# Will this change to a Trainium2 kernel pass its check?

The kernel runs 3 model parts in a row (siglip, confl, internlm) on the 8 cores of one Trainium2 chip. It is written with Tile and Bass and kept as a source tree under src/, which a build step joins into one file. The check builds it, runs it in the instruction-level simulator with the race detector on, and compares the outputs with a reference. The source before the change passes.

## The change

~~~diff
--- a/src/common/exchange.py
+++ b/src/common/exchange.py
@@ -31,6 +31,20 @@
                 )
             if r == 0:
                 self.cc.wait_inc(sem, sum(t.peer_dma_mask.bit_count() for t in to), acquire=[every])
+    def neighbours(self, recv, send):
+        sem = self._sem()
+        for arm in self.tc.SwitchCoreId([mybir.EngineType.Pool], n=128):
+            r, came = arm.logical % 8, 0
+            for side, peer in enumerate((r - 1, r + 1)):
+                if peer in range(8):
+                    to, back = (get_cc_xor_peer_info(arm.logical - r + s, r ^ peer, node_id_4=arm.node_id_4) for s in (r, peer))
+                    self.cc.remote_dma(
+                        recv[:, 1 - side, :], send[:, side, :], remote_sem=sem, pid=to.peer_pid, routing_id=to.peer_routing_id, dma_engine_mask=to.peer_dma_mask
+                    )
+                    came += back.peer_dma_mask.bit_count()
+                else:
+                    self.tc.nc.gpsimd.memset(recv[:, side, :], 0.0)
+            self.cc.wait_inc(sem, came, acquire=[recv])
     def on_first(self, queue, body):
         engines = {"sync": [mybir.EngineType.SP], "scalar": [mybir.EngineType.Activation, mybir.EngineType.SP]}[queue]
         for arm in self.tc.SwitchCoreId(engines, n=128):
--- a/src/common/stream.py
+++ b/src/common/stream.py
@@ -12,12 +12,12 @@
     def whole(self, *items, queue="sync"):
         for tile, src in items:
             self.load(tile, [(tile[:], src)], queue)
-    def rows(self, rows, parts):
+    def rows(self, rows, parts, queue="sync"):
         at, items = 0, []
         for vec, n, w in parts:
             items.append((rows[at : at + n, 0:w], vec.rearrange("(a b) -> a b", b=w)))
             at += n
-        self.load(rows, items)
+        self.load(rows, items, queue)
     def sent(self, *tiles):
         sync = self.tc.nc.sync
         sync.clobber_nop([sync.lower_ap(t[:]) for t in tiles])
--- a/src/confl/load.py
+++ b/src/confl/load.py
@@ -6,11 +6,11 @@
 OP = mybir.AluOpType
 def rows(e):
     s, i = e.cf, e.ins
-    e.stream.rows(s.rows, [(i["confl_" + n][:], 8, 128) for n in VEC])
+    e.stream.load(s.rows3, [(s.rows3[0:120, :], i["confl_taps"].rearrange("j (k p) -> (j k) p", p=128))], "gpsimd")
+    e.stream.rows(s.rows, [(i["confl_" + n][:], 8, 128) for n in VEC], "gpsimd")
     e.nc.gpsimd.memset(s.rows2[:], 0.0)
-    e.stream.rows(s.rows2, [(i["confl_" + n][:], r, 128) for n, r in VEC2])
-    e.stream.load(s.rows3, [(s.rows3[0:120, :], i["confl_taps"].rearrange("j (k p) -> (j k) p", p=128))])
-    e.stream.load(s.cst, [(s.cst[:, n, :, :], i["confl_" + c].rearrange("(t p) f -> p t f", p=128)) for n, c in enumerate(("cos", "sin"))])
+    e.stream.rows(s.rows2, [(i["confl_" + n][:], r, 128) for n, r in VEC2], "gpsimd")
+    e.stream.load(s.cst, [(s.cst[:, n, :, :], i["confl_" + c].rearrange("(t p) f -> p t f", p=128)) for n, c in enumerate(("cos", "sin"))], "gpsimd")
 def vectors(e):
     nc, s = e.nc, e.cf
     consts.columns(e, 7, s.cols, s.rows, 128)
--- a/src/confl/plan.py
+++ b/src/confl/plan.py
@@ -1,5 +1,5 @@
 from src.common.arena import ACT, BF, CONST, F32, MID, W_A, W_B, W_C
-from src.confl.config import K, W, WW
+from src.confl.config import K, PAD, W, WW
 PLAN = {
     "rows": (MID + 8448, [128, 128], BF),
     "rows2": (MID + 11776, [128, 128], BF),
@@ -38,8 +38,8 @@
     "cb": (ACT + 51456, [128, K, W], BF),
     **{f"send{i}": (ACT + 27648 + 3072 * i, [128, 8, 192 if i < 2 else 128], BF) for i in range(3)},
     **{f"recv{i}": (ACT + 36864 + 3072 * i, [128, 8, 192 if i < 2 else 128], BF) for i in range(3)},
-    "hs": (ACT + 20480, [128, K, 14], F32),
-    "halo": (ACT + 22528, [128, 10, K, 14], F32),
+    "hs": (ACT + 20480, [128, 2, K, PAD], F32),
+    "halo": (ACT + 22528, [128, 2, K, PAD], F32),
     "qraw": (ACT + 27648, [128, 2, 512], BF),
     "k": (ACT + 29696, [128, 512], BF),
     "q0": (ACT + 30720, [128, 512], BF),
--- a/src/confl/proj.py
+++ b/src/confl/proj.py
@@ -1,4 +1,4 @@
-from concourse import bass, mybir
+from concourse import mybir
 from src.common import norm, proj
 from src.confl.config import COL2, K, PAD, W, WW
 from src.confl.ffn import vec
@@ -6,12 +6,9 @@
 def window(e):
     nc, s = e.nc, e.cf
     bo = vec(s, "b_o")
-    pid = e.pid_pool
     nc.gpsimd.tensor_tensor(s.xw[:, :, PAD : PAD + W], s.xf[:], norm.spread(bo, W), OP.add)
-    left = s.halo[:, bass.ds(pid, 1), :, PAD : 2 * PAD].rearrange("p a k t -> p (a k) t")
-    right = s.halo[:, bass.ds(pid + 2, 1), :, 0:PAD].rearrange("p a k t -> p (a k) t")
-    nc.gpsimd.tensor_tensor(s.xw[:, :, 0:PAD], left, norm.spread(bo, PAD), OP.add)
-    nc.gpsimd.tensor_tensor(s.xw[:, :, PAD + W : WW], right, norm.spread(bo, PAD), OP.add)
+    nc.gpsimd.tensor_tensor(s.xw[:, :, 0:PAD], s.halo[:, 0, :, :], norm.spread(bo, PAD), OP.add)
+    nc.gpsimd.tensor_tensor(s.xw[:, :, PAD + W : WW], s.halo[:, 1, :, :], norm.spread(bo, PAD), OP.add)
 def project(e):
     s = e.cf
     used = {"src": [s.mixr, s.mixT], "x": [s.xw], "cols": [s.cols2], "out": [s.xa], "copy": [s.xaw]}
--- a/src/confl/qkv.py
+++ b/src/confl/qkv.py
@@ -6,11 +6,9 @@
 OP, AF = mybir.AluOpType, mybir.ActivationFunctionType
 def halo(e):
     nc, s = e.nc, e.cf
-    nc.gpsimd.tensor_copy(s.hs[:, :, 0:PAD], s.xf[:, :, 0:PAD])
-    nc.gpsimd.tensor_copy(s.hs[:, :, PAD : 2 * PAD], s.xf[:, :, W - PAD : W])
-    nc.gpsimd.memset(s.halo[:, 0, :, :], 0.0)
-    nc.gpsimd.memset(s.halo[:, 9, :, :], 0.0)
-    e.X.gather(s.halo[:, 1:9, :, :].rearrange("p r k t -> p r (k t)"), s.hs[:].rearrange("p k t -> p (k t)"))
+    nc.gpsimd.tensor_copy(s.hs[:, 0, :, :], s.xf[:, :, 0:PAD])
+    nc.gpsimd.tensor_copy(s.hs[:, 1, :, :], s.xf[:, :, W - PAD : W])
+    e.X.neighbours(*(x[:].rearrange("p s k t -> p s (k t)") for x in (s.halo, s.hs)))
 def prepare(e):
     s, c = e.cf, COL["b_a"]
     q, k, v = (s.cols2[:, COL2[n] : COL2[n] + 1] for n in ("b_q", "b_k", "b_vln"))
--- a/src/internlm/load.py
+++ b/src/internlm/load.py
@@ -1,7 +1,7 @@
 from src.common import consts
 from src.common.stream import blocks
 def rows(e):
-    e.stream.rows(e.il.rows, [(e.ins["internlm_g_a"][:], 16, 128)])
+    e.stream.rows(e.il.rows, [(e.ins["internlm_g_a"][:], 16, 128)], "gpsimd")
 def vectors(e):
     consts.columns(e, 3, e.il.cols, e.il.rows, 16)
 def angles(e):
--- a/src/schedule.py
+++ b/src/schedule.py
@@ -11,10 +11,10 @@
     e.pid_pool = e.nc.gpsimd.partition_id()
     sg_load.weights(e)
     cf_load.weights_ffn1(e, "up")
+    consts.edges(e)
+    sg_ffn.bias(e)
     cf_load.rows(e)
     il_load.rows(e)
-    consts.edges(e)
-    sg_ffn.bias(e)
     sg_attn.attention(e)
     sg_ffn.prepare(e)
     sg_proj.residual_in(e)
@@ -54,7 +54,7 @@
     cf_qkv.halo(e)
     cache.turn_keys(e, range(7, 10), by_act=True, fill=2)
     cf_load.diagonals(e, range(5, 8))
-    e.stream.sent(e.cf.h0, e.cf.h1, e.cf.hs)
+    e.stream.sent(e.cf.h0, e.cf.h1)
     cf_load.weights_pw1(e, 0)
     cf_load.weights_pw1(e, 1)
     cf_qkv.qkv(e)
--- a/src/siglip/attn.py
+++ b/src/siglip/attn.py
@@ -36,7 +36,6 @@
             return values
 def attention(e):
     nc, s = e.nc, e.sg
-    nc.gpsimd.memset(s.v[:, :, :, DH : DH + 1], 1.0)
     q, k = [s.q0[:], s.q1[:]], [s.k0[:], s.k1[:]]
     fill = Fill(e)
     def send(h, n):
--- a/src/siglip/load.py
+++ b/src/siglip/load.py
@@ -1,7 +1,7 @@
 from concourse import bass, mybir
 from src.common.order import table
 from src.common.stream import blocks
-from src.siglip.config import FF, K, LEFT
+from src.siglip.config import DH, FF, K, LEFT
 AF = mybir.ActivationFunctionType
 def first(e):
     s, i, x = e.sg, e.ins, e.ins["siglip_x"]
@@ -11,6 +11,7 @@
     e.stream.load(s.wqkv, [(s.wqkv[:, j, :, :], i["siglip_w_" + n].rearrange("(p j) f -> p j f", j=K)) for j, n in enumerate("qkv")])
     e.nc.gpsimd.memset(s.rows[32:64, :], 0.0)
     e.nc.gpsimd.memset(s.rowsu[:], 0.0)
+    e.nc.gpsimd.memset(s.v[:, :, :, DH : DH + 1], 1.0)
     for t in (s.q0, s.q1, s.k0, s.k1):
         e.nc.vector.memset(t[:], 0.0)
     full = [(i["siglip_" + n][:], 9, 128) for n in ("b_o", "g_m", "b_m", "b_down", "b_v")]
~~~

## Review

The diff adds a neighbours method to src/common/exchange.py that replaces the gather for the halo and uses its own count and semaphore. This read is to find out how the existing gather takes its semaphore, who increments it and what its wait acquires.

~~~text
$ cat -n src/common/exchange.py | sed -n '1,70p'
1	from concourse import mybir
2	from concourse.replica_groups import get_cc_xor_peer_info
3	class Exchange:
4	    def __init__(self, tc, cc):
5	        self.tc, self.cc, self.used, self.credits = tc, cc, 0, {}
6	    def _sem(self):
7	        self.used += 1
8	        return self.cc.sems[self.used - 1]
9	    def gather(self, every, mine, hold=False):
10	        self.sent(every, mine)(hold)
11	    def sent(self, every, mine):
12	        sem = self._sem()
13	        inc = self.cc.remote_dma_broadcast_einops(every, mine, remote_sem=sem, repeat="R p f -> S p R f")
14	        return lambda hold=False: self.cc.wait_inc(sem, inc, acquire=[every], block_collective=hold)
15	    def scatter(self, recv, send):
16	        self.scattered(recv, send)()
17	    def scattered(self, recv, send):
18	        sem = self._sem()
19	        inc = self.cc.remote_dma_broadcast_einops(
20	            recv.rearrange("p r f -> p (r f)"), send.rearrange("p s f -> p (s f)"), remote_sem=sem, rearrange="R p (S f) -> S p (R f)", sizes={"S": 8}
21	        )
22	        return lambda hold=False: self.cc.wait_inc(sem, inc, acquire=[recv], block_collective=hold)
23	    def to_first(self, every, mine, senders=8):
24	        sem = self._sem()
25	        for arm in self.tc.SwitchCoreId([mybir.EngineType.Pool], n=128):
26	            r = arm.logical % 8
27	            to = [get_cc_xor_peer_info(arm.logical - r + s, s, node_id_4=arm.node_id_4) for s in range(senders)]
28	            if r < senders:
29	                self.cc.remote_dma(
30	                    every[:, r, :], mine, remote_sem=sem, pid=to[r].peer_pid, routing_id=to[r].peer_routing_id, dma_engine_mask=to[r].peer_dma_mask
31	                )
32	            if r == 0:
33	                self.cc.wait_inc(sem, sum(t.peer_dma_mask.bit_count() for t in to), acquire=[every])
34	    def on_first(self, queue, body):
35	        engines = {"sync": [mybir.EngineType.SP], "scalar": [mybir.EngineType.Activation, mybir.EngineType.SP]}[queue]
36	        for arm in self.tc.SwitchCoreId(engines, n=128):
37	            if arm.logical % 8 == 0:
38	                body()
39	    def grant(self, name, *buffers):
40	        sem = self._sem()
41	        signal = self.cc.remote_sem_update_broadcast(sem, release=[b[:] for b in buffers])
42	        self.credits[name] = (sem, signal.ins.remote_sem_inc())
43	    def grant_pieces(self, recv):
44	        for i, piece in enumerate(recv):
45	            self.grant(f"recv{i}", piece)
46	    def claim(self, name):
47	        if name in self.credits:
48	            self.cc.wait_inc(*self.credits.pop(name), block_collective=True)
49	    def centred(self, halls, rall, h, rs):
50	        self.claim("hall")
51	        for every, mine in zip(halls, h):
52	            self.gather(every[:], mine[:].rearrange("p k t -> p (k t)"))
53	        return self.sent(rall[:], rs)
~~~

The gather takes the next semaphore of cc.sems and waits for the increments of all broadcasters with acquire on the destination, so the old halo wait spoke for all ranks and neighbours speaks for adjacent ranks. The diff moves calls in src/schedule.py; this read asks what runs before and after cf_qkv.halo, and what lies around the moved loads.

~~~text
$ cat -n src/schedule.py | sed -n '1,80p'
1	from src.common import consts
2	from src.common.order import keep_warm
3	from src.confl import attn as cf_attn, conv, ffn as cf_ffn, last, load as cf_load, out as cf_out, proj as cf_proj, qkv as cf_qkv
4	from src.internlm import attn as il_attn, cache, load as il_load, out as il_out, qkv as il_qkv
5	from src.siglip import attn as sg_attn, ffn as sg_ffn, load as sg_load, proj as sg_proj, qkv as sg_qkv
6	def siglip(e):
7	    sg_load.first(e)
8	    e.pid_dve = e.nc.vector.partition_id()
9	    keep_warm(e, 5, 18)
10	    sg_qkv.head(e)
11	    e.pid_pool = e.nc.gpsimd.partition_id()
12	    sg_load.weights(e)
13	    cf_load.weights_ffn1(e, "up")
14	    cf_load.rows(e)
15	    il_load.rows(e)
16	    consts.edges(e)
17	    sg_ffn.bias(e)
18	    sg_attn.attention(e)
19	    sg_ffn.prepare(e)
20	    sg_proj.residual_in(e)
21	    keep_warm(e, 4, 3)
22	    e.stream.sent(e.sg.mixs)
23	    cf_load.weights_ffn1(e, "down")
24	    cache.load_keys(e, range(0, 4))
25	    sg_proj.project(e)
26	    sg_ffn.left(e)
27	    cf_load.vectors(e)
28	    il_load.vectors(e)
29	    cf_load.diagonals(e, range(0, 2))
30	    e.stream.sent(e.sg.h0, e.sg.h1)
31	    cf_load.weights_qkv(e)
32	    cache.load_values(e, range(0, 2))
33	    cache.load_keys(e, range(4, 7))
34	    sg_ffn.up(e)
35	    sg_ffn.down(e)
36	    cf_ffn.prepare(e, "f1", e.cf.f1up, 5)
37	    cf_load.rotary(e)
38	    sg_ffn.total(e)
39	def confl(e):
40	    cf_ffn.norm_first(e)
41	    cf_load.diagonals(e, range(2, 5))
42	    cache.turn_keys(e, range(0, 4), by_act=True, fill=2)
43	    e.stream.sent(e.cf.h0, e.cf.h1, e.c.rs)
44	    cf_load.weights_out(e)
45	    il_load.angles(e)
46	    cache.load_keys(e, range(10, 13))
47	    cf_ffn.first(e)
48	    cf_qkv.prepare(e)
49	    cache.turn_keys(e, range(4, 7), by_act=True)
50	    e.stream.sent(e.cf.send2)
51	    cache.load_keys(e, range(7, 10))
52	    cf_ffn.total(e)
53	    cf_qkv.normed(e)
54	    cf_qkv.halo(e)
55	    cache.turn_keys(e, range(7, 10), by_act=True, fill=2)
56	    cf_load.diagonals(e, range(5, 8))
57	    e.stream.sent(e.cf.h0, e.cf.h1, e.cf.hs)
58	    cf_load.weights_pw1(e, 0)
59	    cf_load.weights_pw1(e, 1)
60	    cf_qkv.qkv(e)
61	    arrived = cf_attn.attention(e)
62	    cf_proj.window(e)
63	    conv.bias(e)
64	    sg_ffn.turned(e)
65	    cache.turn_keys(e, (11, 10))
66	    keep_warm(e, 3, 4)
67	    arrived(hold=True)
68	    sg_ffn.send(e)
69	    cf_proj.project(e)
70	    e.stream.sent(e.cf.mixs)
71	    cf_load.weights_pw2(e, 0)
72	    cf_load.weights_pw2(e, 1)
73	    cache.load_keys(e, range(13, 16))
74	    cf_load.weights_ffn2(e)
75	    sg_ffn.store(e)
76	    cf_qkv.release(e)
77	    conv.gate(e)
78	    il_load.weights_qkv(e)
79	    conv.taps(e)
80	    conv.finish(e)
~~~

The lines show cf_ffn.total and cf_qkv.normed before halo and cf_qkv.qkv, attention and window after it, with sent on h0, h1 and hs at line 57. This read of src/confl/qkv.py, the module of the changed halo, asks what collectives stand around the halo send and what release grants.

~~~text
$ cat -n src/confl/qkv.py | sed -n '1,75p'
1	from concourse import mybir
2	from src.common import fold, norm
3	from src.common.order import aps, banks, busy, sems
4	from src.confl.config import COL, COL2, K, PAD, SCALE, W
5	from src.confl.ffn import vec
6	OP, AF = mybir.AluOpType, mybir.ActivationFunctionType
7	def halo(e):
8	    nc, s = e.nc, e.cf
9	    nc.gpsimd.tensor_copy(s.hs[:, :, 0:PAD], s.xf[:, :, 0:PAD])
10	    nc.gpsimd.tensor_copy(s.hs[:, :, PAD : 2 * PAD], s.xf[:, :, W - PAD : W])
11	    nc.gpsimd.memset(s.halo[:, 0, :, :], 0.0)
12	    nc.gpsimd.memset(s.halo[:, 9, :, :], 0.0)
13	    e.X.gather(s.halo[:, 1:9, :, :].rearrange("p r k t -> p r (k t)"), s.hs[:].rearrange("p k t -> p (k t)"))
14	def prepare(e):
15	    s, c = e.cf, COL["b_a"]
16	    q, k, v = (s.cols2[:, COL2[n] : COL2[n] + 1] for n in ("b_q", "b_k", "b_vln"))
17	    spans = [(0, 128, q, SCALE, q), (128, 128, k, 1.0, k), (256, 128, v, 1.0, None)]
18	    fold.fold(e, s.wqkv, K, spans, vec(s, "g_a"), s.b16[:, c : c + 8], 5, {"b16": s.b16, "gain": s.cols, "out": s.cols2})
19	def normed(e):
20	    s = e.cf
21	    norm.center(e, s.xf, s.xm, K, W, 1, s.h, s.sq[:, :, 0:W], [1, 2], {"x": [s.xf, s.xm], "sq": s.sq}, AF.Exp, 5)
22	    e.X.centred(s.hall, s.rall, s.h, e.c.rs[:, 0:W])()
23	    e.nc.gpsimd.memset(s.q0[64:128, :], 0.0)
24	    e.nc.gpsimd.memset(s.q1[0:64, :], 0.0)
25	def qkv(e):
26	    nc, s, A = e.nc, e.cf, e.A
27	    pe, dv, ac = sems(e, "pe", "dv", "ac")
28	    order = ((1, "b_k", 1.0, s.qraw[:, 1, :]), (0, "b_q", SCALE, s.qraw[:, 0, :]), (2, "b_vln", 1.0, s.vT[:]))
29	    done = {
30	        (pe, 5): aps(s.wqkv, s.hall0, s.hall1, e.c.rotT, s.qraw) + banks(e, 3, 4, 5, 6, 7), (pe, 6): aps(e.c.ones_b) + banks(e, 2), (ac, 3): aps(s.qraw, s.vT, s.cols2) + banks(e, 3, 4, 5),
31	        (dv, 5): aps(s.k), (dv, 8): aps(s.q0), (dv, 9): aps(s.q1), (dv, 10): aps(s.rall, s.qraw, s.t1, s.t2, s.cos, s.sin) + banks(e, 3, 4, 5, 6, 7),
32	    }
33	    with e.tc.tile_critical(done=done):
34	        for half, hall in enumerate(s.hall):
35	            for n, (i, _, _, _) in enumerate(order):
36	                for k in range(4):
37	                    lhsT = s.wqkv[:, 4 * half + k, i * 128 : (i + 1) * 128]
38	                    op = nc.tensor.matmul(A.f32(3 + n, 8, 64), lhsT=lhsT, rhs=hall[:, :, k * 64 : (k + 1) * 64], start=half + k == 0, stop=half * k == 3)
39	                if half:
40	                    op.then_inc(pe, 1)
41	        def scaled(n, count):
42	            i, b, scale, out = order[n]
43	            nc.vector.wait_ge(pe, n + 1)
44	            nc.vector.tensor_tensor(A.f32(3 + n, 8, 64), A.f32(3 + n, 8, 64), s.rall[:], OP.mult).then_inc(dv, 1)
45	            nc.scalar.wait_ge(dv, count)
46	            nc.scalar.activation(out, A.f32(3 + n, 512), AF.Identity, bias=s.cols2[:, COL2[b] : COL2[b] + 1], scale=scale).then_inc(ac, 1)
47	        scaled(0, 1)
48	        scaled(1, 2)
49	        for n in range(2):
50	            i = 1 - n
51	            nc.tensor.wait_ge(ac, n + 1)
52	            nc.tensor.matmul(A.f32(6 + n, 512), lhsT=e.c.rotT[:], rhs=s.qraw[:, i, :], start=True, stop=True).then_inc(pe, 1)
53	            nc.vector.wait_ge(ac, n + 1)
54	            nc.vector.tensor_tensor(s.t1[:, i, :], s.qraw[:, i, :], s.cos[:], OP.mult).then_inc(dv, 1)
55	            nc.vector.wait_ge(pe, 4 + n)
56	            nc.vector.tensor_tensor(s.t2[:, i, :], A.f32(6 + n, 512), s.sin[:], OP.mult).then_inc(dv, 1)
57	            nc.vector.wait_ge(dv, 3 * n + 4)
58	            for rows, out in ((slice(0, 64), s.q0), (slice(64, 128), s.q1)) if n else ((slice(0, 128), s.k),):
59	                nc.vector.tensor_tensor(out[rows, :], s.t1[rows, i, :], s.t2[rows, i, :], OP.add).then_inc(dv, 1)
60	        scaled(2, 10)
61	        busy(e, 2, 7).then_inc(pe, 1)
62	def release(e):
63	    e.X.grant("hall", e.cf.hall0, e.cf.hall1, e.cf.rall)
~~~

The diff gives new shapes to hs and halo in src/confl/plan.py. This read asks which tiles of that plan share the bytes at ACT + 20480 and ACT + 22528.

~~~text
$ cat -n src/confl/plan.py | sed -n '1,75p'
1	from src.common.arena import ACT, BF, CONST, F32, MID, W_A, W_B, W_C
2	from src.confl.config import K, W, WW
3	PLAN = {
4	    "rows": (MID + 8448, [128, 128], BF),
5	    "rows2": (MID + 11776, [128, 128], BF),
6	    "bpw": (CONST + 768, [128, 16], F32),
7	    "rows3": (MID + 8704, [128, 128], BF),
8	    "cst": (MID + 8960, [128, 2, 4, 32], BF),
9	    "rep": (MID + 9472, [128, 2, 4, 128], BF),
10	    "cols": (CONST + 2432, [128, 128], F32),
11	    "cols2": (CONST + 2944, [128, 36], F32),
12	    "b16": (CONST + 5664, [128, 128], BF),
13	    "taps": (CONST + 3104, [128, 120], F32),
14	    "cos": (CONST + 3584, [128, 512], BF),
15	    "sin": (CONST + 4608, [128, 512], BF),
16	    "f1up": (W_B, [128, K, 512], BF),
17	    "f1down": (W_B + 8192, [128, 4, 1024], BF),
18	    "wqkv": (W_C, [128, K, 384], BF),
19	    "wo": (W_C + 6144, [128, K, 1024], BF),
20	    "pw1a": (W_A + 16384, [128, 4, 2048], BF),
21	    "pw1b": (W_A + 32768, [128, 4, 2048], BF),
22	    "pw2a": (W_B, [128, 4, 1024], BF),
23	    "pw2b": (W_B + 8192, [128, 4, 1024], BF),
24	    "f2up": (W_C, [128, K, 512], BF),
25	    "f2down": (W_C + 8192, [128, 4, 1024], BF),
26	    **{f"diag{k}": (MID + 3840 * k, [128, 15, 128], BF) for k in range(8)},
27	    "xf": (ACT, [128, K, W], F32),
28	    "xb": (ACT + 2048, [128, K, W], F32),
29	    "cen": (ACT + 4096, [128, K, WW], F32),
30	    "sq": (ACT + 6592, [128, K, WW], BF),
31	    "h0": (ACT + 7840, [128, 4, W], BF),
32	    "h1": (ACT + 8352, [128, 4, W], BF),
33	    "hall0": (ACT + 9216, [128, 8, 4 * W], BF),
34	    "hall1": (ACT + 13312, [128, 8, 4 * W], BF),
35	    **{f"hid{m}": (ACT + 22528 + 1024 * m, [128, 512], BF) for m in range(4)},
36	    "rall": (ACT + 18432, [128, 8, W], F32),
37	    "xm": (ACT + 50432, [128, K, W], BF),
38	    "cb": (ACT + 51456, [128, K, W], BF),
39	    **{f"send{i}": (ACT + 27648 + 3072 * i, [128, 8, 192 if i < 2 else 128], BF) for i in range(3)},
40	    **{f"recv{i}": (ACT + 36864 + 3072 * i, [128, 8, 192 if i < 2 else 128], BF) for i in range(3)},
41	    "hs": (ACT + 20480, [128, K, 14], F32),
42	    "halo": (ACT + 22528, [128, 10, K, 14], F32),
43	    "qraw": (ACT + 27648, [128, 2, 512], BF),
44	    "k": (ACT + 29696, [128, 512], BF),
45	    "q0": (ACT + 30720, [128, 512], BF),
46	    "q1": (ACT + 48416, [128, 512], BF),
47	    "t1": (ACT + 31744, [128, 2, 512], BF),
48	    "t2": (ACT + 36864, [128, 2, 512], BF),
49	    "v": (ACT + 40960, [128, 4, 2, 65], BF),
50	    "P": (ACT + 9216, [128, 5, 512], BF),
51	    "small": (ACT + 20928, [128, 64], F32),
52	    "PT": (ACT + 31744, [128, 2, 4, 526], BF),
53	    "mixs": (ACT + 42016, [78, 8, 128], BF),
54	    "vT": (ACT + 44064, [128, 512], BF),
55	    "mixr": (ACT + 45088, [78, 8, 128], BF),
56	    "mixT": (ACT + 21184, [128, K, WW], BF),
57	    "xw": (ACT + 31744, [128, K, WW], F32),
58	    "xa": (ACT + 34240, [128, K, WW], F32),
59	    "sig": (ACT + 36736, [128, K, WW], F32),
60	    **{f"u{g}": (ACT + 39232 + 640 * g, [128, 4, WW], BF) for g in range(2)},
61	    "cv": (ACT + 27648, [128, K, W], F32),
62	    **{f"us{i}": (ACT + 40480 + 512 * i, [128, 4, W], BF) for i in range(2)},
63	    "xaw": (ACT + 22528, [128, K, WW], BF),
64	    **{f"hw{i}": (ACT + 25024 + 640 * i, [128, 4, WW + 1], BF) for i in range(2)},
65	    "recvx": (W_B, [128, 8, 64], F32),
66	    "recvz": (W_B + 2048, [128, 8, 128], BF),
67	    "xs": (MID + 2048, [128, 8, 64], F32),
68	    "sendz": (MID + 4096, [128, 8, 128], BF),
69	    **{f"hidz{m}": (MID + 6144 + 256 * m, [128, 128], BF) for m in range(4)},
70	    "xz": (MID + 7168, [128, K, 16], F32),
71	    "cenz": (MID + 7680, [128, K, 16], F32),
72	    "cgz": (MID + 29696, [128, K, 16], F32),
73	    "sqz": (MID + 30208, [128, K, 16], BF),
74	    "yz": (MID + 30464, [128, K, 16], BF),
75	    "xmz": (ACT + 46080, [128, K, 16], BF),
~~~

In src/confl/plan.py hid0 covers ACT + 22528 to 23552 and the old slots 1 to 8 began at ACT + 22976, so the new remote writes hit bytes on which the old halo itself had just a local memset (slot 0), and which hid0 also covers; release grants the hall. The diff also moves a memset of e.sg.v; this read of src/siglip/plan.py asks what shares v's bytes and ACT + 22528.

~~~text
$ cat -n src/siglip/plan.py | sed -n '1,55p'
1	from src.common.arena import ACT, BF, CONST, F32, KT, MID, W_A
2	from src.siglip.config import FF, K, LEFT, W
3	PLAN = {
4	    "rows": (KT + 27648, [128, 128], BF),
5	    "cols": (CONST + 1824, [128, 49], F32),
6	    "rowsu": (KT + 31648, [6, 128], BF),
7	    "up": (CONST + 2048, [128, 6], F32),
8	    "b16": (CONST + 5920, [128, 9], BF),
9	    "wqkv": (W_A, [128, 3, K, 144], BF),
10	    "wo": (W_A + 7776, [128, K, 1152], BF),
11	    "wup": (W_A + 28512, [128, K, FF], BF),
12	    "wdown": (W_A + 37728, [128, 4, 1152], BF),
13	    "wupx": (KT + 27904, [128, K, 2 * LEFT], BF),
14	    "wdownx": (MID + 23040, [LEFT, 2, 1152], BF),
15	    **{f"xin{t}": (KT + 2304 * t, [128, 1152], BF) for t in range(4)},
16	    "xn": (KT + 9216, [128, 4, 1152], BF),
17	    "hT": (KT + 18432, [128, K, 512], BF),
18	    **{n: (ACT + 27648 + 1024 * i, [128, 512], BF) for i, n in enumerate(("q0", "q1", "k0", "k1"))},
19	    "v": (ACT + 31744, [128, 4, 2, 73], BF),
20	    "P": (KT + 9216, [128, 5, 512], BF),
21	    "PT": (ACT + 36000, [128, 2, 4, 512], BF),
22	    "small": (ACT + 51584, [128, 64], F32),
23	    "top": (ACT + 51840, [128, 16], F32),
24	    "mixs": (ACT + 44512, [64, 8, 144], BF),
25	    "mixr": (ACT + 46816, [64, 8, 144], BF),
26	    "xo": (ACT + 49120, [64, 1152], BF),
27	    "mixT": (ACT, [128, K, W], BF),
28	    "ga16": (ACT + 51424, [128, 2, K], BF),
29	    "ga": (ACT + 51488, [128, 2, K], F32),
30	    "x1": (ACT + 1152, [128, K, W], F32),
31	    "xb": (ACT + 3456, [128, K, W], F32),
32	    "rall": (ACT + 5760, [128, 8, W], F32),
33	    "sq": (ACT + 8064, [128, K, W], BF),
34	    "hall0": (ACT + 9216, [128, 8, 4 * W], BF),
35	    "hall1": (ACT + 13312, [128, 8, 5 * W], BF),
36	    "h0": (ACT + 18432, [128, 4, W], BF),
37	    "h1": (ACT + 18944, [128, 5, W], BF),
38	    **{f"hid{m}": (ACT + 19584 + 1024 * m, [128, 512], BF) for m in range(4)},
39	    "hidx": (ACT + 23680, [LEFT, 2, W], BF),
40	    "xm": (ACT + 24704, [128, K, W], BF),
41	    **{f"send{i}": (ACT + 27648 + 3072 * i, [128, 8, 192], BF) for i in range(3)},
42	    **{f"recv{i}": (ACT + 36864 + 3072 * i, [128, 8, 192], BF) for i in range(3)},
43	    "yT": (ACT + 47264, [128, K, W], BF),
44	    "yn": (ACT + 49280, [128, 576], BF),
45	    "yall": (ACT + 9216, [128, 8, 576], BF),
46	}
47	ARRIVALS = ("mixr", "hall0", "hall1", "rall", "recv0", "recv1", "recv2", "yall")
~~~

The confl plan places vectors rows at MID offsets and the diff puts their loads on the gpsimd queue, drops hs from sent and changes Stream.rows. This read of src/common/stream.py asks how load and sent order a queue.

~~~text
$ cat -n src/common/stream.py | sed -n '1,40p'
1	RINGS = {"sync": 16, "scalar": 2, "gpsimd": 2}
2	class Stream:
3	    def __init__(self, tc):
4	        self.tc, self.turn = tc, dict.fromkeys(RINGS, 0)
5	        self.ring = {q: [tc.alloc_semaphore(f"load_{q}{i}") for i in range(n)] for q, n in RINGS.items()}
6	    def load(self, tile, parts, queue="sync"):
7	        sem = self.ring[queue][self.turn[queue] % RINGS[queue]]
8	        self.turn[queue] += 1
9	        with self.tc.tile_critical(done={(sem, 16 * len(parts)): [tile[:]]}):
10	            for out, src in parts:
11	                getattr(self.tc.nc, queue).dma_start(out=out, in_=src).then_inc(sem, 16)
12	    def whole(self, *items, queue="sync"):
13	        for tile, src in items:
14	            self.load(tile, [(tile[:], src)], queue)
15	    def rows(self, rows, parts):
16	        at, items = 0, []
17	        for vec, n, w in parts:
18	            items.append((rows[at : at + n, 0:w], vec.rearrange("(a b) -> a b", b=w)))
19	            at += n
20	        self.load(rows, items)
21	    def sent(self, *tiles):
22	        sync = self.tc.nc.sync
23	        sync.clobber_nop([sync.lower_ap(t[:]) for t in tiles])
24	    def came(self, *tiles):
25	        sync = self.tc.nc.sync
26	        sync.keepalive_nop([sync.lower_ap(t[:]) for t in tiles])
27	def blocks(ap):
28	    return ap.rearrange("(k p) f -> p k f", p=128)
~~~

Siglip v lies at ACT + 31744 just past q0 to k1, and the gpsimd ring has 2 semaphores against 16 on sync. Hazards: semaphore reuse on gpsimd, bytes of hs after the dropped sent, remote writes at ACT + 22528, and partial arms. This grep asks where the library defines the calls involved.

~~~text
$ grep -rnE 'def (SwitchCoreId|remote_dma|wait_inc|tile_critical|clobber_nop|_?switch_core_id|get_cc_xor_peer_info|remote_dma_broadcast_einops)\b|class \w*Switch\w*|class CoreId\w*|clear_sem|sem_clear|reuse' lib/concourse
(library or docs, not printed)
~~~

The plans show halo, hs and v at ACT offsets, and the gpsimd ring is in Stream. This grep over src asks which other loads or tiles use the gpsimd queue, which tiles lie at ACT + 19000 to 23999 or 31000 to 32999, and where hs and ARRIVALS are used.

~~~text
$ grep -rnE 'gpsimd"|ACT \+ (19|20|21|22|23|31|32)[0-9]{3}\b|ARRIVALS|\.hs\b|SwitchCoreId|wait_inc|MID \+ (7|8|9|10|11|12)[0-9]{3}\b' src
src/main.py:6:from src.confl.plan import ARRIVALS as CF_ARRIVALS, PLAN as CF_PLAN
src/main.py:8:from src.internlm.plan import ARRIVALS as IL_ARRIVALS, PLAN as IL_PLAN
src/main.py:11:from src.siglip.plan import ARRIVALS as SG_ARRIVALS, PLAN as SG_PLAN
src/main.py:25:        layers = ((self.sg, SG_ARRIVALS), (self.cf, CF_ARRIVALS), (self.il, IL_ARRIVALS))
src/schedule.py:57:    e.stream.sent(e.cf.h0, e.cf.h1, e.cf.hs)
src/internlm/plan.py:4:    "rows": (MID + 11520, [128, 128], BF),
src/internlm/plan.py:33:ARRIVALS = ("mall", "yall")
src/common/stream.py:1:RINGS = {"sync": 16, "scalar": 2, "gpsimd": 2}
src/common/consts.py:36:    e.stream.whole((e.c.edge, e.nc.inline_tensor(table, name="edges")[bass.ds(e.pid_pool, 1), :].to_broadcast([128, 2])), queue="gpsimd")
src/common/exchange.py:14:        return lambda hold=False: self.cc.wait_inc(sem, inc, acquire=[every], block_collective=hold)
src/common/exchange.py:22:        return lambda hold=False: self.cc.wait_inc(sem, inc, acquire=[recv], block_collective=hold)
src/common/exchange.py:25:        for arm in self.tc.SwitchCoreId([mybir.EngineType.Pool], n=128):
src/common/exchange.py:33:                self.cc.wait_inc(sem, sum(t.peer_dma_mask.bit_count() for t in to), acquire=[every])
src/common/exchange.py:36:        for arm in self.tc.SwitchCoreId(engines, n=128):
src/common/exchange.py:48:            self.cc.wait_inc(*self.credits.pop(name), block_collective=True)
src/confl/plan.py:4:    "rows": (MID + 8448, [128, 128], BF),
src/confl/plan.py:5:    "rows2": (MID + 11776, [128, 128], BF),
src/confl/plan.py:7:    "rows3": (MID + 8704, [128, 128], BF),
src/confl/plan.py:8:    "cst": (MID + 8960, [128, 2, 4, 32], BF),
src/confl/plan.py:9:    "rep": (MID + 9472, [128, 2, 4, 128], BF),
src/confl/plan.py:35:    **{f"hid{m}": (ACT + 22528 + 1024 * m, [128, 512], BF) for m in range(4)},
src/confl/plan.py:41:    "hs": (ACT + 20480, [128, K, 14], F32),
src/confl/plan.py:42:    "halo": (ACT + 22528, [128, 10, K, 14], F32),
src/confl/plan.py:47:    "t1": (ACT + 31744, [128, 2, 512], BF),
src/confl/plan.py:51:    "small": (ACT + 20928, [128, 64], F32),
src/confl/plan.py:52:    "PT": (ACT + 31744, [128, 2, 4, 526], BF),
src/confl/plan.py:56:    "mixT": (ACT + 21184, [128, K, WW], BF),
src/confl/plan.py:57:    "xw": (ACT + 31744, [128, K, WW], F32),
src/confl/plan.py:63:    "xaw": (ACT + 22528, [128, K, WW], BF),
src/confl/plan.py:70:    "xz": (MID + 7168, [128, K, 16], F32),
src/confl/plan.py:71:    "cenz": (MID + 7680, [128, K, 16], F32),
src/confl/plan.py:80:    "yall": (MID + 8192, [128, 8, 512], BF),
src/confl/plan.py:82:ARRIVALS = ("mixr", "hall0", "hall1", "rall", "recv0", "recv1", "recv2", "recvx", "recvz", "halo", "zall", "yall")
src/confl/qkv.py:9:    nc.gpsimd.tensor_copy(s.hs[:, :, 0:PAD], s.xf[:, :, 0:PAD])
src/confl/qkv.py:10:    nc.gpsimd.tensor_copy(s.hs[:, :, PAD : 2 * PAD], s.xf[:, :, W - PAD : W])
src/confl/qkv.py:13:    e.X.gather(s.halo[:, 1:9, :, :].rearrange("p r k t -> p r (k t)"), s.hs[:].rearrange("p k t -> p (k t)"))
src/siglip/plan.py:19:    "v": (ACT + 31744, [128, 4, 2, 73], BF),
src/siglip/plan.py:38:    **{f"hid{m}": (ACT + 19584 + 1024 * m, [128, 512], BF) for m in range(4)},
src/siglip/plan.py:39:    "hidx": (ACT + 23680, [LEFT, 2, W], BF),
src/siglip/plan.py:47:ARRIVALS = ("mixr", "hall0", "hall1", "rall", "recv0", "recv1", "recv2", "yall")
(42 lines in all)
~~~

The grep over lib showed tile_critical in lib/concourse/tile_rust.pyi at 849 and no wait_inc in its 40 lines; the one over src showed edges loading on gpsimd at consts.py line 36, halo in ARRIVALS, and src/main.py line 25 reading ARRIVALS. This read asks how main.py treats ARRIVALS, places tiles and builds cc.

~~~text
$ cat -n src/main.py | sed -n '1,65p'
1	from src.common import consts, order
2	from src.common.arena import Arena
3	from src.common.exchange import Exchange
4	from src.common.stream import Stream
5	from src.confl.config import SHARDS as CF_SHARDS
6	from src.confl.plan import ARRIVALS as CF_ARRIVALS, PLAN as CF_PLAN
7	from src.internlm.config import SHARDS as IL_SHARDS
8	from src.internlm.plan import ARRIVALS as IL_ARRIVALS, PLAN as IL_PLAN
9	from src.schedule import run
10	from src.siglip.config import SHARDS as SG_SHARDS
11	from src.siglip.plan import ARRIVALS as SG_ARRIVALS, PLAN as SG_PLAN
12	ALL = ("core_a", "core_b", "hbm")
13	TRANSFERS = 40
14	class Env:
15	    def __init__(self, tc, ins, outs):
16	        self.tc, self.nc, self.ins, self.outs = tc, tc.nc, ins, outs
17	        self.A = Arena(tc.nc)
18	        self.c = self.A.place_all(consts.PLAN)
19	        self.sg = self.A.place_all(SG_PLAN, "sg_")
20	        self.cf = self.A.place_all(CF_PLAN, "cf_")
21	        self.il = self.A.place_all(IL_PLAN, "il_")
22	        self.sem = order.allocate(tc)
23	        self.stream = Stream(tc)
24	    def arrivals(self):
25	        layers = ((self.sg, SG_ARRIVALS), (self.cf, CF_ARRIVALS), (self.il, IL_ARRIVALS))
26	        return [getattr(tensors, n)[:] for tensors, names in layers for n in names]
27	def input_shard_spec():
28	    shards = {**SG_SHARDS, **CF_SHARDS, **IL_SHARDS}
29	    return {k: tuple(ALL if d else None for d in dims) for k, dims in shards.items()}
30	def tile_stack_siglip_confl_internlm_kernel(tc, ins, outs):
31	    e = Env(tc, ins, outs)
32	    with tc.manual_schedule():
33	        consts.build(e)
34	        with tc.collective(replica_groups=[list(range(8))], shared_outs=e.arrivals(), sems=TRANSFERS) as cc:
35	            e.X = Exchange(tc, cc)
36	            run(e)
37	            assert e.X.used == TRANSFERS, e.X.used
~~~

ARRIVALS become shared_outs of one collective under manual_schedule, and Exchange must take exactly 40 semaphores, which holds as neighbours takes one in place of one. The grep pointed to lib/concourse/tile_rust.pyi line 849 for tile_critical; this read asks how done semaphores are reused, which decides the two-semaphore gpsimd ring.

~~~text
$ cat -n lib/concourse/tile_rust.pyi | sed -n '845,920p'
(library or docs, not printed)
~~~

The stub at tile_rust.pyi 849 to 855 gives the signature of tile_critical and not how done semaphores are reused, so the question on the gpsimd ring stays open. This grep over docs asks what is said of done, of release, of wait_inc acquire and of remote_dma, which decide the ring and the arms.

~~~text
$ grep -rnE 'done=|`done`|wait_inc|acquire|SwitchCoreId|remote_dma\b|shared_outs|clobber_nop' docs
(library or docs, not printed)
~~~

The docs grep pointed to 02-tile.md lines 118 to 180 for sections with done and to line 87 for remote writers; it says counts start at a section's entry, so sections may share a semaphore. This read asks whether back-to-back gpsimd loads on one semaphore are held apart.

~~~text
$ cat -n docs/trainium-docs/programming-models/02-tile.md | sed -n '118,184p'
(library or docs, not printed)
~~~

The lines bear on the ring question: with done=, this core's increments of a listed semaphore are held back till the section before has reached its count. Not opened, and so still open: remote_dma and wait_inc in unequal arms, the bodies of ffn and attention, and siglip's use of v. The question now is the result of the check.

## Verdict

1. The change replaces the halo gather by sends to adjacent ranks, moves five loads to the gpsimd queue and sets the ones of siglip's v earlier.
2. Slots: rank r sends hs half 0 to slot 1 of r-1 and half 1 to slot 0 of r+1. Window reads slot 0 as left and slot 1 as right; ranks 0 and 7 zero the missing slot. The count sums the masks of the actual senders on a fresh semaphore, and main.py line 37 still counts 40.
3. Memory: the new halo starts on cf hid0 (ACT + 22528), as part of the old remote range did from 22976. The hall gather in normed (qkv.py line 22) comes before the halo send, so a peer has likely finished with hid0. The body of the feed-forward was not read, so this is weighed as likely closed.
4. The lost sync of all ranks: mixr (ACT + 45088) overlaps neither halo nor cf recv2; its sender was not read, so this stays open at low weight.
5. hs leaves sent. No later confl tile in the printed plan covers ACT + 20480 to 20928.
6. The gpsimd ring of 2: Tile holds back this core's increments of a semaphore listed in done= till the section before has reached its count, so reuse likely opens no semaphore race.
7. v (ACT + 31744) starts where k1 ends. Its other writers were not read.
8. The weightiest open risk is the unequal arms; to_first already has such arms. It likely passes.

Forecast: passes.

## The check

~~~text
tile_stack_siglip_confl_internlm.py: 37 modules, 2067 lines
Relative error of output 0 in the simulator: 3.686e-03
Relative error of output 1 in the simulator: 5.273e-03
Relative error of output 2 in the simulator: 6.304e-03
1 passed
~~~

## What the pass rests on

The check passed with three outputs within 6.304e-03, so the unequal arms, which the earlier lines left open, did no harm. The halo is guarded by wait_inc with acquire on recv and a count that sums the masks of each rank's actual senders, two on ranks 1 to 6 and one on ranks 0 and 7. This grep asks where lib/concourse/tile.py documents wait_inc.

~~~text
$ grep -rnE 'wait_inc|acquire' lib/concourse/tile.py
(library or docs, not printed)
~~~

The grep pointed to lines 727 to 801 of lib/concourse/tile.py, where wait_inc is defined. This read asks which later accesses wait for the arrivals.

~~~text
$ cat -n lib/concourse/tile.py | sed -n '727,805p'
(library or docs, not printed)
~~~

The diff's window reads both slots of halo on Pool, and project follows it. This read of src/confl/proj.py in its changed form asks which instructions consume the arrivals and what Pool does before them.

~~~text
$ cat -n src/confl/proj.py | sed -n '1,30p'
1	from concourse import mybir
2	from src.common import norm, proj
3	from src.confl.config import COL2, K, PAD, W, WW
4	from src.confl.ffn import vec
5	OP = mybir.AluOpType
6	def window(e):
7	    nc, s = e.nc, e.cf
8	    bo = vec(s, "b_o")
9	    nc.gpsimd.tensor_tensor(s.xw[:, :, PAD : PAD + W], s.xf[:], norm.spread(bo, W), OP.add)
10	    nc.gpsimd.tensor_tensor(s.xw[:, :, 0:PAD], s.halo[:, 0, :, :], norm.spread(bo, PAD), OP.add)
11	    nc.gpsimd.tensor_tensor(s.xw[:, :, PAD + W : WW], s.halo[:, 1, :, :], norm.spread(bo, PAD), OP.add)
12	def project(e):
13	    s = e.cf
14	    used = {"src": [s.mixr, s.mixT], "x": [s.xw], "cols": [s.cols2], "out": [s.xa], "copy": [s.xaw]}
15	    bv = s.cols2[:, COL2["b_v"] : COL2["b_v"] + 8]
16	    proj.project(e, K, WW, [s.wo], s.xw, s.xa, s.xaw, [0, 1, 2, 3], used, recv=s.mixr[:].rearrange("p r f -> p (r f)"), bias=bv, src=s.mixT)
~~~

Exchange.neighbours is the place of the wait. This read of src/common/exchange.py asks how the count and the acquire are written there.

~~~text
$ cat -n src/common/exchange.py | sed -n '23,50p'
23	    def to_first(self, every, mine, senders=8):
24	        sem = self._sem()
25	        for arm in self.tc.SwitchCoreId([mybir.EngineType.Pool], n=128):
26	            r = arm.logical % 8
27	            to = [get_cc_xor_peer_info(arm.logical - r + s, s, node_id_4=arm.node_id_4) for s in range(senders)]
28	            if r < senders:
29	                self.cc.remote_dma(
30	                    every[:, r, :], mine, remote_sem=sem, pid=to[r].peer_pid, routing_id=to[r].peer_routing_id, dma_engine_mask=to[r].peer_dma_mask
31	                )
32	            if r == 0:
33	                self.cc.wait_inc(sem, sum(t.peer_dma_mask.bit_count() for t in to), acquire=[every])
34	    def neighbours(self, recv, send):
35	        sem = self._sem()
36	        for arm in self.tc.SwitchCoreId([mybir.EngineType.Pool], n=128):
37	            r, came = arm.logical % 8, 0
38	            for side, peer in enumerate((r - 1, r + 1)):
39	                if peer in range(8):
40	                    to, back = (get_cc_xor_peer_info(arm.logical - r + s, r ^ peer, node_id_4=arm.node_id_4) for s in (r, peer))
41	                    self.cc.remote_dma(
42	                        recv[:, 1 - side, :], send[:, side, :], remote_sem=sem, pid=to.peer_pid, routing_id=to.peer_routing_id, dma_engine_mask=to.peer_dma_mask
43	                    )
44	                    came += back.peer_dma_mask.bit_count()
45	                else:
46	                    self.tc.nc.gpsimd.memset(recv[:, side, :], 0.0)
47	            self.cc.wait_inc(sem, came, acquire=[recv])
48	    def on_first(self, queue, body):
49	        engines = {"sync": [mybir.EngineType.SP], "scalar": [mybir.EngineType.Activation, mybir.EngineType.SP]}[queue]
50	        for arm in self.tc.SwitchCoreId(engines, n=128):
~~~

The lines show that window reads both slots on Pool and that ranks 1 to 6 sum two senders at line 44. The question is what the check prints when the count covers one sender.

Line 44 of src/common/exchange.py sums the increments of both neighbours, so the wait for the halo is met once both transfers have arrived. With the plain assignment, a rank with two neighbours announces the increments of one, although both peers raise the same semaphore. The wait can then be met by the increments of either sender or by a mix, and the reads of halo at lines 10 and 11 of src/confl/proj.py are not ordered behind both transfers. The race detector should name a semaphore race.

~~~diff
--- a/src/common/exchange.py
+++ b/src/common/exchange.py
@@ -41,7 +41,7 @@
                     self.cc.remote_dma(
                         recv[:, 1 - side, :], send[:, side, :], remote_sem=sem, pid=to.peer_pid, routing_id=to.peer_routing_id, dma_engine_mask=to.peer_dma_mask
                     )
-                    came += back.peer_dma_mask.bit_count()
+                    came = back.peer_dma_mask.bit_count()
                 else:
                     self.tc.nc.gpsimd.memset(recv[:, side, :], 0.0)
             self.cc.wait_inc(sem, came, acquire=[recv])
~~~

The build likely succeeds and the run fails with SemaphoreRace on the halo semaphore, on cores 1 to 6, which have two senders; cores 0 and 7 count their one sender rightly.

~~~text
tile_stack_siglip_confl_internlm.py: 37 modules, 2067 lines
E   concourse.bass_interp.WorkerRaceCondition: Worker process crashed during simulation: 2 (exit code 1), 4 (exit code 1), 5 (exit code 1), 6 (exit code 1)
E   Worker 2 raised bass_rust.SemaphoreRace: Pool (I-2974) waits for semaphore $156 collective_21_88 >= 16, which can be met by core 0 (I-2172) (incremented it to 16) and also by core 2 (I-2177) (incremented it to 32): on hardware the wait may pass after either.
E   (The other workers' errors are in this exception's `raised`, and on stderr.)
1 failed
~~~

## Why

In Exchange.neighbours (src/common/exchange.py), ranks 1 to 6 get halo slots from two adjacent ranks, ranks 0 and 7 from one, all on one semaphore; line 44 adds each sender's mask bit count to came, and line 47 announces the sum with acquire=[recv]. window in src/confl/proj.py then reads both slots. This version passed. With line 44 keeping just the last sender's count, worker 2, which is core 1, raised SemaphoreRace: Pool waited for at least 16, which core 0's increment to 16 or core 2's increment to 32 could meet. The runs bear out the summed count; they do not isolate the moved loads, the earlier memset of v, hs leaving sent, or acquire. In these runs, the halo wait held when its count covered every sender's increments, and failed when it counted one of two senders.

Read before the verdict: src/common/exchange.py:1-70, src/schedule.py:1-80, src/confl/qkv.py:1-75, src/confl/plan.py:1-75, src/siglip/plan.py:1-55, src/common/stream.py:1-40, src/main.py:1-65, lib/concourse/tile_rust.pyi:845-920, docs/trainium-docs/programming-models/02-tile.md:118-184.
